# Will this change to a Trainium2 kernel pass its check?

The kernel runs 3 model parts in a row (fnetl, yuan, dsdec) on the 8 cores of one Trainium2 chip. It is written with Tile and Bass and kept as a source tree under src/, which a build step joins into one file. The check builds it, runs it in the instruction-level simulator with the race detector on, and compares the outputs with a reference. The source before the change passes.

## The change

~~~diff
--- a/src/common/plan.py
+++ b/src/common/plan.py
@@ -139,7 +139,7 @@
     "CTX": ("W6", 3808, (128, 512), bf),
     "OS0": ("W7", 0, (128, 8, 24), bf),
     "OS1": ("W7", 384, (128, 8, 24), bf),
-    "Y2T": ("W8", 0, (128, 16, 24), bf),
+    "Y2T": ("W8", 0, (128, 8, 24, 2), bf),
     "SG3": ("W9", 0, (128, 6, 24), bf),
     "GT3": ("W2", 0, (128, 2, 6, 24), f32),
     "FR0": ("F", 0, (128, 8, 192), bf),
@@ -147,8 +147,8 @@
     "FS0": ("W9", 576, (128, 8, 24), bf),
     "FS1": ("W9", 960, (128, 8, 24), bf),
     "HID3": ("W9", 1344, (128, 6, 24), bf),
-    "Y2R0": ("W11", 0, (128, 1024), bf),
-    "Y2R1": ("W11", 2048, (128, 1024), bf),
+    "Y2R0": ("W11", 0, (48, 512), bf),
+    "Y2R1": ("W11", 2048, (48, 512), bf),
     "QS": ("OUT", 0, (24, 1224), bf),
     "GQ": ("OUT", 2464, (24, 1224), bf),
     "KT": ("W13", 0, (128, 3), bf),
--- a/src/dsdec/stage_finish.py
+++ b/src/dsdec/stage_finish.py
@@ -1,26 +1,31 @@
 from concourse import mybir
 from src.dsdec.config import B, KD
 ADD, BF = mybir.AluOpType.add, mybir.dt.bfloat16
+HALF = KD // 2
 def run(kit):
     nc, a, pe, act, dve = kit.nc, kit.arena, kit.pe, kit.act, kit.dve
     with kit.section("dsdec_finish") as s:
         kit.fill(s, 4, 18)
+        y, full = a["Y2T"], []
         for part in range(2):
-            total, m = a.bank(part, 192), slice(KD // 2 * part, KD // 2 * part + KD // 2)
             own = a[f"FS{part}"][:].rearrange("p m t -> p (m t)")
             for r in range(8):
                 got = a[f"FR{part}"][:, r, :] if r else own
-                ins = nc.tensor.matmul(total, a["CB"][:, :128], got, start=r == 0, stop=r == 7)
-            pe.hold(nc.vector, pe.tick(ins))
-            n = dve.tick(nc.vector.tensor_tensor(a["Y2T"][:, m, :], total.rearrange("p (m t) -> p m t", m=KD // 2), a["X4"][:, m, :], ADD))
-            dve.hold(nc.tensor, n)
-            rows, out = a.bank(2 + part, 1024, rows=B, dtype=BF), a[f"Y2R{part}"][:B, :]
-            for j in range(8):
-                ins = nc.tensor.transpose(rows[:, 128 * j : 128 * j + 128], a["Y2T"][:, 8 * part + j, :], a["CB"][:, :128])
-            line, copy = (dve, nc.vector.tensor_copy) if part else (act, nc.scalar.copy)
+                ins = nc.tensor.matmul(a.bank(part, HALF * B), a["CB"][:, :128], got, start=r == 0, stop=r == 7)
+            full.append(pe.tick(ins))
+        for part in range(2):
+            total = a.bank(part, HALF * B).rearrange("p (m t) -> p m t", m=HALF)
+            pe.hold(nc.vector, full[part])
+            n = dve.tick(nc.vector.tensor_tensor(y[:, :, :, part], total, a["X4"][:, HALF * part : HALF * part + HALF, :], ADD))
+        dve.hold(nc.tensor, n)
+        for half, (line, copy) in enumerate(((act, nc.scalar.copy), (dve, nc.vector.tensor_copy))):
+            rows = a.bank(2 + half, 512, rows=2 * B, dtype=BF)
+            for j in range(4):
+                both = y[:, 4 * half + j].rearrange("p t h -> p (t h)")
+                ins = nc.tensor.transpose(rows[:, 128 * j : 128 * j + 128], both, a["CB"][:, :128])
             pe.hold(line.engine, pe.tick(ins))
-            line.tick(copy(out, rows))
-            s.ends(line, a[f"Y2R{part}"])
+            line.tick(copy(a[f"Y2R{half}"][:], rows))
+            s.ends(line, a[f"Y2R{half}"])
         s.last()
         s.ends(pe, *a.get("FR0", "FR1", "FS0", "FS1", "CB", "Y2T"))
         s.ends(dve, *a.get("X4", "Y2T"))
--- a/src/schedule.py
+++ b/src/schedule.py
@@ -84,7 +84,7 @@
         dsdec_ffn.run(kit)
         send(*sums)
     dsdec_finish.run(kit)
-    for part in range(2):
-        cols = slice(1024 * part, 1024 * part + 1024)
-        nc.sync.dma_start(kit.outs[2][:, cols], a[f"Y2R{part}"][:24, :])
+    out = kit.outs[2][:, :].rearrange("t (h j) -> (t h) j", h=2)
+    for half, engine in enumerate((nc.scalar, nc.sync)):
+        engine.dma_start(out[:, 512 * half : 512 * half + 512], a[f"Y2R{half}"][:])
 
~~~

## Review

The diff rewrites the store loop at the end of src/schedule.py, moving one of two output stores from nc.sync to nc.scalar. What stands before dsdec_finish.run there, and which engines issue the stores around it?

~~~text
$ cat -n src/schedule.py | sed -n '30,92p'
30	    dsdec(kit)
31	    assert not kit.stream.pending, kit.stream.pending[0].key
32	def halves(kit, name):
33	    return (gather(flat(kit.arena[f"{name}{part}"]), kit.arena[f"IN{part}"][:]) for part in range(2))
34	def scatter_parts(kit):
35	    return (scatter(kit.arena[f"OUT{part}"][:], kit.arena[f"SUM{part}"][:]) for part in range(2))
36	def store(kit, engine, out, rows):
37	    for _ in kit.exchange.on_root([engine.engine]):
38	        engine.dma_start(out, rows)
39	def fnetl(kit):
40	    a, exchange = kit.arena, kit.exchange
41	    stage_rows.run(kit, kit.nc.scalar.partition_id())
42	    exchange.send(*halves(kit, "X1B"))
43	    stage_ffn.run(kit)
44	    with exchange.over(*a.get("SUM0", "SUM1", "GZ", "RATEZ")):
45	        exchange.send(*scatter_parts(kit))
46	        prepare.turn_angles(kit, (4, 5))
47	        stage_norm.run(kit)
48	        exchange.send(gather(flat(a["ZR"]), a["GZ"][:]), gather(a["LNZ"][:, 40:80], a["RATEZ"][:]))
49	def yuan(kit):
50	    a, exchange, send = kit.arena, kit.exchange, kit.exchange.send
51	    with exchange.over(*a.get("SUM0", "SUM1", "IN0", "IN1", "RATE")):
52	        stage_attention.run(kit)
53	        send(*scatter_parts(kit))
54	        stage_cache.turn(kit, 1, fill=10)
55	        yuan_norm.run(kit)
56	        exchange.start(*halves(kit, "H2T"), gather(a["LNR"][:, 80:120], a["RATE"][:]))
57	        stage_cache.turn(kit, 0)
58	        exchange.arrive(block=True)
59	    yuan_ffn.first(kit)
60	    send(to_root(a["Y0R"][:80, :], a["Y0G"][:], lambda r: a["Y0G"][:, r, :]))
61	    store(kit, kit.nc.gpsimd, kit.outs[0][:, :].rearrange("(r p) f -> p r f", r=8), a["Y0G"][:])
62	    yuan_ffn.run(kit)
63	    last_rows = [gather(flat(a[f"P24{part}"]), a[f"GX{part}"][:]) for part in range(2)]
64	    rows = [scatter(a[f"OUT{part}"][:], a[f"IN{part}"][:]) for part in range(2)]
65	    send(*(x for pair in zip(last_rows, rows) for x in pair))
66	def dsdec(kit):
67	    nc, a, send = kit.nc, kit.arena, kit.exchange.send
68	    stage_cache.run(kit)
69	    stage_queries.first(kit)
70	    stage_queries.run(kit)
71	    send(scatter_tokens(a["QS"][:], a["GQ"][:]))
72	    stage_attend.run(kit)
73	    kit.tc.no_sync_barrier()
74	    send(*(scatter_rows(a["CTX"][32 * b : 32 * b + 16, :], a["GC"][8 * b : 8 * b + 8]) for b in range(3)))
75	    stage_out.run(kit)
76	    rows = to_root(a["Y1R"][:], a["Y1G"][:], lambda r: a["Y1G"][:, r, :])
77	    sums = [to_root(flat(a[f"FS{h}"]), a[f"FR{h}"][:], lambda r, h=h: a[f"FR{h}"][:, r, :], own=False) for h in range(2)]
78	    products = [gather(flat(a[f"OS{h}"]), a[f"GO{h}"][:]) for h in range(2)]
79	    with kit.exchange.over(*a.get("GO0", "GO1", "Y1G"), *(part.dst for part in sums)):
80	        kit.exchange.start(*products)
81	        stage_finish.run(kit)
82	        send(rows)
83	        store(kit, nc.sync, kit.outs[1][:, :].rearrange("(r p) (h f) -> (p h) r f", r=8, h=2), a["Y1G"][:])
84	        dsdec_ffn.run(kit)
85	        send(*sums)
86	    dsdec_finish.run(kit)
87	    for part in range(2):
88	        cols = slice(1024 * part, 1024 * part + 1024)
89	        nc.sync.dma_start(kit.outs[2][:, cols], a[f"Y2R{part}"][:24, :])
~~~

Lines 86-89 show dsdec_finish.run is followed by two nc.sync stores, with store(kit, nc.sync, ...) at line 83 ahead; line 85 sends FS. The diff relies on s.ends to release Y2R to those stores. What do ends and last in kit.section do about waits?

~~~text
$ cat -n src/common/section.py | sed -n '1,70p'
1	class Section:
2	    def __init__(self, kit, name):
3	        self.kit, self.done = kit, {}
4	        self.guard = kit.tc.tile_critical(name=name, done=self.done)
5	    def __enter__(self):
6	        for line in self.kit.lines:
7	            line.n = 0
8	        self.kit.arena.touched.clear()
9	        self.kit.arena.used.clear()
10	        self.kit.stream.enter(self)
11	        self.guard.__enter__()
12	        return self
13	    def ends(self, line, *tensors):
14	        self.at(line.sem, line.n, tensors)
15	    def ends_all(self, *lines):
16	        for line in lines:
17	            self.ends(line, *(self.kit.arena.banks[i] for i in sorted(self.kit.arena.touched)))
18	    def at(self, sem, value, tensors):
19	        self.done.setdefault((sem, value), []).extend(t[:] for t in tensors)
20	    def last(self):
21	        for line in self.kit.lines:
22	            if line.n:
23	                line.chain()
24	                line.tick(line.engine.nop())
25	                self.at(line.sem, line.n, ())
26	    def __exit__(self, *exc):
27	        self.kit.stream.close()
28	        listed = {t.name for tensors in self.done.values() for t in tensors}
29	        missing = {name for name in self.kit.arena.used if self.kit.arena.placed[name].name not in listed}
30	        assert exc[0] or not missing, f"done= leaves out {sorted(missing)}: the section would drain"
31	        for line in self.kit.lines:
32	            assert exc[0] or not line.n or (line.sem, line.n) in self.done, "last() is missing"
33	        return self.guard.__exit__(*exc)
~~~

section.py lines 13-26 show ends records the line's count as of the call, last adds a chained nop per line with a count, and __enter__ at 6-7 resets line.n. What follows the diff's hunk in src/dsdec/stage_finish.py, where banks are closed?

~~~text
$ cat -n src/dsdec/stage_finish.py | sed -n '1,40p'
1	from concourse import mybir
2	from src.dsdec.config import B, KD
3	ADD, BF = mybir.AluOpType.add, mybir.dt.bfloat16
4	def run(kit):
5	    nc, a, pe, act, dve = kit.nc, kit.arena, kit.pe, kit.act, kit.dve
6	    with kit.section("dsdec_finish") as s:
7	        kit.fill(s, 4, 18)
8	        for part in range(2):
9	            total, m = a.bank(part, 192), slice(KD // 2 * part, KD // 2 * part + KD // 2)
10	            own = a[f"FS{part}"][:].rearrange("p m t -> p (m t)")
11	            for r in range(8):
12	                got = a[f"FR{part}"][:, r, :] if r else own
13	                ins = nc.tensor.matmul(total, a["CB"][:, :128], got, start=r == 0, stop=r == 7)
14	            pe.hold(nc.vector, pe.tick(ins))
15	            n = dve.tick(nc.vector.tensor_tensor(a["Y2T"][:, m, :], total.rearrange("p (m t) -> p m t", m=KD // 2), a["X4"][:, m, :], ADD))
16	            dve.hold(nc.tensor, n)
17	            rows, out = a.bank(2 + part, 1024, rows=B, dtype=BF), a[f"Y2R{part}"][:B, :]
18	            for j in range(8):
19	                ins = nc.tensor.transpose(rows[:, 128 * j : 128 * j + 128], a["Y2T"][:, 8 * part + j, :], a["CB"][:, :128])
20	            line, copy = (dve, nc.vector.tensor_copy) if part else (act, nc.scalar.copy)
21	            pe.hold(line.engine, pe.tick(ins))
22	            line.tick(copy(out, rows))
23	            s.ends(line, a[f"Y2R{part}"])
24	        s.last()
25	        s.ends(pe, *a.get("FR0", "FR1", "FS0", "FS1", "CB", "Y2T"))
26	        s.ends(dve, *a.get("X4", "Y2T"))
27	        s.ends_all(pe, act, dve)
~~~

The diff uses kit.fill, a.bank, pe.hold, dve.tick and chained line counts, whose meaning decides the ordering of matmul, add and transpose. Where in src/ are bank, hold, tick, chain, fill and the arena get functions defined?

~~~text
$ grep -rnE 'def (bank|hold|tick|chain|fill|get|__getitem__|start|arrive|send|over|on_root|ends|last|close|enter|step|place)\b|Y2R|Y2T|"W11"|"W8"' src
src/schedule.py:89:        nc.sync.dma_start(kit.outs[2][:, cols], a[f"Y2R{part}"][:24, :])
src/common/norm.py:4:def over(ap, blocks):
src/common/section.py:13:    def ends(self, line, *tensors):
src/common/section.py:20:    def last(self):
src/common/kit.py:20:    def fill(self, s, bank, count):
src/common/arena.py:18:    def __getitem__(self, name):
src/common/arena.py:28:    def get(self, *names):
src/common/arena.py:30:    def bank(self, i, cols, *, rows=128, at=0, dtype=mybir.dt.float32):
src/common/lines.py:6:    def tick(self, instruction):
src/common/lines.py:10:    def hold(self, engine, count=None):
src/common/lines.py:12:    def chain(self):
src/common/stream.py:17:    def enter(self, section):
src/common/stream.py:37:    def start(self, load):
src/common/stream.py:47:    def close(self):
src/common/stream.py:54:    def hold(self, engine, *keys):
src/common/plan.py:17:    "W8": 1280,
src/common/plan.py:19:    "W11": 4096,
src/common/plan.py:51:    "Y0R": ("W11", 2048, (128, 1024), bf),
src/common/plan.py:62:    "Y0T": ("W8", 0, (128, 8, 80), bf),
src/common/plan.py:99:    "Y1T": ("W8", 0, (128, 8, 40, 2), bf),
src/common/plan.py:101:    "Y1R": ("W11", 0, (80, 1024), bf),
src/common/plan.py:102:    "XM": ("W11", 0, (128, 16, 24), bf),
src/common/plan.py:142:    "Y2T": ("W8", 0, (128, 16, 24), bf),
src/common/plan.py:150:    "Y2R0": ("W11", 0, (128, 1024), bf),
src/common/plan.py:151:    "Y2R1": ("W11", 2048, (128, 1024), bf),
src/common/fold.py:4:def start(kit, bank, residual):
src/common/exchange.py:27:    def over(self, *outs, rooted=False):
src/common/exchange.py:34:    def send(self, *parts):
src/common/exchange.py:44:    def start(self, *parts):
src/common/exchange.py:50:    def arrive(self, *, block=False):
src/common/exchange.py:65:    def on_root(self, engines):
src/build.py:181:    def place(name):
src/dsdec/stage_finish.py:15:            n = dve.tick(nc.vector.tensor_tensor(a["Y2T"][:, m, :], total.rearrange("p (m t) -> p m t", m=KD // 2), a["X4"][:, m, :], ADD))
src/dsdec/stage_finish.py:17:            rows, out = a.bank(2 + part, 1024, rows=B, dtype=BF), a[f"Y2R{part}"][:B, :]
src/dsdec/stage_finish.py:19:                ins = nc.tensor.transpose(rows[:, 128 * j : 128 * j + 128], a["Y2T"][:, 8 * part + j, :], a["CB"][:, :128])
src/dsdec/stage_finish.py:23:            s.ends(line, a[f"Y2R{part}"])
src/dsdec/stage_finish.py:25:        s.ends(pe, *a.get("FR0", "FR1", "FS0", "FS1", "CB", "Y2T"))
src/dsdec/stage_finish.py:26:        s.ends(dve, *a.get("X4", "Y2T"))
src/dsdec/stage_queries.py:13:    def enter(self, s, part):
~~~

The grep placed Y1R, XM and Y2R0 at offset 0 of W11 and Y1T, Y0T, Y2T in W8 (plan.py 62, 99-102, 142, 150). Hazards now open: shared bytes of W11 and W8, bank reuse with interleaved parts, scalar's store racing its own copy, counts, blocked queues. How does arena.py, where __getitem__ and bank are defined, place tiles?

~~~text
$ cat -n src/common/arena.py | sed -n '1,60p'
1	from concourse import mybir
2	from src.common.plan import PLACES, REGIONS
3	BANK = 512
4	SIZE = {mybir.dt.bfloat16: 2, mybir.dt.float32: 4}
5	class Arena:
6	    def __init__(self, nc):
7	        self.nc, self.placed = nc, {}
8	        total = sum(REGIONS.values())
9	        nc.alloc_sbuf_tensor("arena", [128, total], mybir.dt.uint8, align_bytes=64)
10	        base = nc.sbuf_base - total
11	        self.start = {}
12	        for name, size in REGIONS.items():
13	            self.start[name] = base
14	            base += size
15	        self.touched = set()
16	        self.used = set()
17	        self.banks = [nc.alloc_psum_tensor(f"bank{i}", [128, BANK], mybir.dt.float32) for i in range(8)]
18	    def __getitem__(self, name):
19	        self.used.add(name)
20	        if name not in self.placed:
21	            region, offset, shape, dtype = PLACES[name]
22	            size = SIZE[dtype]
23	            for n in shape[1:]:
24	                size *= n
25	            assert offset + size <= REGIONS[region], (name, offset + size, REGIONS[region])
26	            self.placed[name] = self.nc.alloc_sbuf_tensor_at(name, list(shape), dtype, offset=self.start[region] + offset)
27	        return self.placed[name]
28	    def get(self, *names):
29	        return [self[name] for name in names]
30	    def bank(self, i, cols, *, rows=128, at=0, dtype=mybir.dt.float32):
31	        self.touched.add(i)
32	        whole = self.banks[i][:]
33	        return (whole if dtype == mybir.dt.float32 else whole.bitcast(dtype))[:rows, at : at + cols]
~~~

The same grep pointed to src/common/lines.py lines 6, 10 and 12 for tick, hold and chain. The counts full[0], full[1] and n in the diff are decided there: what does each line of lines.py do with the count and the semaphore?

~~~text
$ grep -rnE . src/common/lines.py
1:class Line:
2:    def __init__(self, tc, engine, name):
3:        self.engine = engine
4:        self.sem = tc.alloc_semaphore(f"line_{name}")
5:        self.n = 0
6:    def tick(self, instruction):
7:        instruction.then_inc(self.sem, 1)
8:        self.n += 1
9:        return self.n
10:    def hold(self, engine, count=None):
11:        engine.wait_ge(self.sem, self.n if count is None else count)
12:    def chain(self):
13:        self.engine.wait_ge(self.sem, self.n)
~~~

The grep pointed to src/common/exchange.py lines 27-65 for over, send, start, arrive and on_root, which stand ahead of dsdec_finish in schedule.py lines 79-86. Which engines and semaphores do those use?

~~~text
$ cat -n src/common/exchange.py | sed -n '1,80p'
1	from contextlib import contextmanager
2	from typing import NamedTuple
3	from concourse import mybir
4	from concourse.libnrt import PhysicalAddress, get_dma_mask_from_physical, logical_to_physical_core_id
5	CORES = [list(range(8))]
6	ARMS = 128
7	class Part(NamedTuple):
8	    src: object
9	    dst: object
10	    form: dict
11	    slot: object = None
12	    own: bool = True
13	def gather(src, dst):
14	    return Part(src, dst, dict(repeat="R p f -> S p R f"))
15	def scatter(src, dst):
16	    return Part(src, dst, dict(rearrange="R p S f -> S p R f"))
17	def scatter_tokens(src, dst):
18	    return Part(src, dst, dict(rearrange="R (S b) c -> S (b R) c"))
19	def scatter_rows(src, dst):
20	    return Part(src, dst, dict(rearrange="R (S h) c -> S R h c"))
21	def to_root(src, dst, slot, own=True):
22	    return Part(src, dst, {}, slot, own)
23	class Exchange:
24	    def __init__(self, tc):
25	        self.tc, self.opened, self.sems, self.under_way = tc, None, [], []
26	    @contextmanager
27	    def over(self, *outs, rooted=False):
28	        outs = [out[:] for out in outs]
29	        with self.tc.collective(replica_groups=CORES, shared_outs=outs, sems=len(outs), alternate_barrier_sems=rooted) as cc:
30	            self.opened, self.sems = cc, list(cc.sems)
31	            yield
32	            assert not self.sems and not self.under_way, f"{len(self.sems)} sends are missing"
33	            self.opened = None
34	    def send(self, *parts):
35	        rooted = [part for part in parts if part.slot]
36	        if not self.opened:
37	            with self.over(*(part.dst for part in parts), rooted=len(rooted) == len(parts)):
38	                return self.send(*parts)
39	        self.start(*(part for part in parts if not part.slot))
40	        self.arrive(block=bool(rooted))
41	        if rooted:
42	            self._to_root([(part, self.sems.pop(0)) for part in rooted])
43	        self.tc.no_sync_barrier()
44	    def start(self, *parts):
45	        for part in parts:
46	            arrived = self.sems.pop(0)
47	            step = self.opened.remote_dma_broadcast_einops(part.dst, part.src, remote_sem=arrived, **part.form)
48	            self.under_way.append((part.dst, arrived, step))
49	        self.tc.no_sync_barrier()
50	    def arrive(self, *, block=False):
51	        for dst, arrived, step in self.under_way:
52	            self.opened.wait_inc(arrived, step, acquire=[dst], block_collective=block)
53	        self.under_way = []
54	    def _to_root(self, parts):
55	        cc = self.opened
56	        for arm in self.tc.SwitchCoreId([mybir.EngineType.Pool], n=ARMS):
57	            rank, root = place_of(arm)
58	            engines = get_dma_mask_from_physical(int(arm), root.phys)
59	            for part, arrived in parts:
60	                if rank or part.own:
61	                    cc.remote_dma(part.slot(rank), part.src, remote_sem=arrived, pid=root.pnc, routing_id=root.rid, dma_engine_mask=engines)
62	            if rank == 0:
63	                for part, arrived in parts:
64	                    cc.wait_inc(arrived, sum(masks_to_root(arm)[0 if part.own else 1 :]), acquire=[part.dst])
65	    def on_root(self, engines):
66	        for arm in self.tc.SwitchCoreId(engines, n=ARMS):
67	            if place_of(arm)[0] == 0:
68	                yield arm
69	def place_of(arm):
70	    rank = arm.logical % 8
71	    return rank, PhysicalAddress.from_phys(logical_to_physical_core_id(arm.logical - rank, arm.node_id_4))
72	def masks_to_root(arm):
73	    cores = [logical_to_physical_core_id(arm.logical + r, arm.node_id_4) for r in range(8)]
74	    return [get_dma_mask_from_physical(core, int(arm)).bit_count() for core in cores]
~~~

lines.py 6-13 show that tick adds one increment of the line's semaphore and raises n by 1, and that hold is a wait_ge on a count; arena.py 26 gives fixed addresses. Still open is Y2R0, which is copied and stored by scalar. How does the library use tile_critical's done?

~~~text
$ grep -rnE 'tile_critical|\bdone\b' lib/concourse
(library or docs, not printed)
~~~

The grep did not itself show the mechanism, yet it pointed to tile_rust.pyi lines 849-854, where tile_critical takes done as a dict from pairs of semaphore and count to lists of APs. Does its description say how a same-engine consumer, such as the scalar DMA of Y2R0, is made to wait?

~~~text
$ cat -n lib/concourse/tile_rust.pyi | sed -n '845,924p'
(library or docs, not printed)
~~~

Lines 849-855 give the signature of tile_critical with no text on same-engine consumers, so that question stays open. Does a page of docs/ say how done pairs are waited on by later accesses, a DMA issued by the same engine included?

~~~text
$ grep -rnE 'done=|same engine|same-engine' docs
(library or docs, not printed)
~~~

The grep pointed to docs/trainium-docs/programming-models/02-tile.md lines 118-170: listed tiles are finished when their keys are reached. Y2T is listed under pe and dve, Y2R under act or dve. What does that page say a section must satisfy, and how are later accesses by an engine of the body treated?

~~~text
$ cat -n docs/trainium-docs/programming-models/02-tile.md | sed -n '116,172p'
(library or docs, not printed)
~~~

Page lines 143-144, 153-154 and 157 answer: what comes after the section and depends on how the body used a tile in done= is held until that tile's listed value, tensors that alloc_sbuf_tensor_at placed on shared bytes under different names are ordered at the edges as aliases, counts start at entry. Still open: W11 and W8 neighbours, the fill's bank, KD and B, integer-indexed 4-D tiles. What do the defining lines and Y1T's users show?

~~~text
$ grep -rnE '"(W8|W11)"|"(X4|CB|FS[01]|FR[01])": |"Y1T"|Y1R|"XM"|scalar\.dma_start|outs\[2\]|bank\(bank|KD\b.* = |\bB\b.* = |y\[:, ' src
src/schedule.py:76:    rows = to_root(a["Y1R"][:], a["Y1G"][:], lambda r: a["Y1G"][:, r, :])
src/schedule.py:89:        nc.sync.dma_start(kit.outs[2][:, cols], a[f"Y2R{part}"][:24, :])
src/common/evacuate.py:11:            outs.append(a.bank(banks[m % len(banks)], 8 * tokens))
src/common/kit.py:23:            ins = nc.tensor.matmul(self.arena.bank(bank, 256), zero[:, :128], zero[:], start=True, stop=True)
src/common/constants.py:52:    turned = a.bank(bank, ROWS, dtype=mybir.dt.bfloat16)
src/common/plan.py:17:    "W8": 1280,
src/common/plan.py:19:    "W11": 4096,
src/common/plan.py:24:    "CB": ("K", 0, (128, 444), bf),
src/common/plan.py:51:    "Y0R": ("W11", 2048, (128, 1024), bf),
src/common/plan.py:62:    "Y0T": ("W8", 0, (128, 8, 80), bf),
src/common/plan.py:99:    "Y1T": ("W8", 0, (128, 8, 40, 2), bf),
src/common/plan.py:101:    "Y1R": ("W11", 0, (80, 1024), bf),
src/common/plan.py:102:    "XM": ("W11", 0, (128, 16, 24), bf),
src/common/plan.py:133:    "X4": ("W1", 0, (128, 16, 24), f32),
src/common/plan.py:142:    "Y2T": ("W8", 0, (128, 16, 24), bf),
src/common/plan.py:145:    "FR0": ("F", 0, (128, 8, 192), bf),
src/common/plan.py:146:    "FR1": ("F", 3072, (128, 8, 192), bf),
src/common/plan.py:147:    "FS0": ("W9", 576, (128, 8, 24), bf),
src/common/plan.py:148:    "FS1": ("W9", 960, (128, 8, 24), bf),
src/common/plan.py:150:    "Y2R0": ("W11", 0, (128, 1024), bf),
src/common/plan.py:151:    "Y2R1": ("W11", 2048, (128, 1024), bf),
src/common/fold.py:6:    kit.nc.tensor.matmul(kit.arena.bank(bank, 320), identity, residual, start=True, stop=False)
src/common/fold.py:10:        ins = nc.tensor.matmul(a.bank(bank, 320), a["CB"][:, :128], got[:, r, :], start=first and r == 0, stop=r == 7)
src/fnetl/config.py:3:KD, KT = D // 128, T // 128
src/fnetl/stage_ffn.py:61:                    a.bank(bank, HALF), a["WD1"][:, k, cols(m)], a["H1"][:, k, HALF * h : HALF * h + HALF],
src/fnetl/stage_ffn.py:66:        rows = [a.bank(bank, HALF).rearrange("p (s t) -> p s t", s=4) for bank in banks]
src/fnetl/dft.py:26:                a.bank(bank, 160, at=at), a["X"][:, i, cols(m)], ctt[:, i, :],
src/fnetl/dft.py:35:        both = a.bank(bank, 160 * blocks).rearrange("p (m c t) -> p m c t", m=blocks, c=2)
src/dsdec/config.py:1:B, D, HEADS, LATENT, TURNED, PAST = 24, 2048, 16, 512, 64, 1024
src/dsdec/config.py:3:KD = D // 128
src/dsdec/stage_cache.py:15:        out = a.bank(banks[n % len(banks)], width, rows=rows, dtype=BF)
src/dsdec/stage_ffn.py:22:        gates, ups = ([a.bank(bank, 3 * B).rearrange("p (m t) -> p m t", m=3) for bank in banks] for banks in ((1, 6), (2, 7)))
src/dsdec/stage_attend.py:11:        turned = a.bank(banks[head], (KC + 1) * B, dtype=BF).rearrange("p (k t) -> p k t", t=B)
src/dsdec/new_token.py:28:    out = a.bank(bank, B, rows=64, dtype=BF)
src/yuan/config.py:3:KD = D // 128
src/yuan/project.py:40:        out = kit.arena.bank(bank, len(TT))
src/yuan/project.py:64:        out = kit.arena.bank(bank, 256, rows=count, at=at)
src/yuan/project.py:74:        ins = scaled(kit.arena["V"][:count, i, :], kit.arena.bank(bank, 256, rows=count, at=at), self.column[:count, i : i + 1])
src/yuan/stage_ffn.py:10:    gate, up = (kit.arena.bank(bank, T) for bank in BANKS[m % 4])
src/yuan/stage_ffn.py:79:            dve.tick(nc.vector.tensor_tensor(a[f"P24{part}"][:], late, a["XM"][:, 8 * part : 8 * part + 8, :], mybir.AluOpType.add))
(51 lines in all)
~~~

The grep answered most: X4 lies in W1, CB in K, FR in F, FS in W9, so none of these shares W11 or W8; fill line 23 uses the bank it is given, 4. Lines using Y1T's last index were cut off, so integer indexing of a 4-D tile was not shown. Does the changed kernel pass?

## Verdict

1. The change puts Y2T in order (m, t, half), transposes 48 columns at a time, writes Y2R as 48 rows of 512, and moves one store to scalar.
2. Values: Y2T[p, m, t, h] holds feature 1024h + 128m + p, as KD is 16. Transposing gives row 2t + h, column 128m + p, which is the (t h) j view of outs[2]; half selects columns 512·half onward. This matches the old result.
3. Body order: lines.py 6-13 wait on counts. Each add awaits the count of its own half's last matmul, both adds give dve 2, which PE awaits before any transpose; act and dve each await the last transpose of the rows they copy. Banks 0-3 are apart, fill has bank 4 (kit.py 23). No wait points backward.
4. Memory: Y2T remains 768 bytes of W8's 1280. Y2R0 takes W11 bytes 0-1024, Y2R1 2048-3072. XM and Y1R share bytes with Y2R0, and arena.py 26 places each under its own name with alloc_sbuf_tensor_at, so Tile orders accesses to them at the section's edges as aliases (02-tile.md 153-154). The body's other operands lie in K, F, W9 and W1.
5. The largest risk is scalar's store overtaking scalar's own copy. s.ends lists Y2R0 at act 1 and Y2R1 at dve 3, and by 02-tile.md 153 Tile holds what comes after the section and depends on how the body used a tile in done= until that tile's listed value. It closes on that text; the compiled wait was not seen.
6. Queue: scalar's store is the last instruction the kernel issues on scalar, so nothing on that engine waits behind it. Integer indexing of the 4-D tile stays unshown, likely fine.

Forecast: passes.

## The check

~~~text
tile_stack_fnetl_yuan_dsdec.py: 39 modules, 1974 lines
Relative error of output 0 in the simulator: 2.731e-03
Relative error of output 1 in the simulator: 6.042e-03
Relative error of output 2 in the simulator: 7.195e-03
1 passed
~~~

## What the pass rests on

The changed kernel passed, with relative error 7.195e-03 on output 2. The dve count n=2 before the transposes is now what covers both interleaved halves of Y2T. Which lines of the simulator raise the conflict message and the race, so that the way of failing at count 1 can be told?

~~~text
$ grep -rnE 'potentially conflicting|RaceCondition|def check_race|def .*race' lib/concourse
(library or docs, not printed)
~~~

Those lines placed the race classes in race_detector.pyi 41-54 but did not show where the conflict message is raised, so which report comes first stays open. PE's hold at dve count n is lowered by one. Does the check fail, and with a race or with a read of another tensor's bytes?

The wait dve.hold(nc.tensor, n) with n=2 lets PE transpose Y2T only after both adds. In the changed layout each 48-column transpose reads the bytes of both halves, so the count of the first add covers just half of what is read. With n - 1 nothing orders the second add, which writes y[:, :, :, 1] on DVE, before the transposes on PE. The read can then meet unwritten odd elements, or bytes last written through another tensor in W8.

~~~diff
--- a/src/dsdec/stage_finish.py
+++ b/src/dsdec/stage_finish.py
@@ -17,7 +17,7 @@
             total = a.bank(part, HALF * B).rearrange("p (m t) -> p m t", m=HALF)
             pe.hold(nc.vector, full[part])
             n = dve.tick(nc.vector.tensor_tensor(y[:, :, :, part], total, a["X4"][:, HALF * part : HALF * part + HALF, :], ADD))
-        dve.hold(nc.tensor, n)
+        dve.hold(nc.tensor, n - 1)
         for half, (line, copy) in enumerate(((act, nc.scalar.copy), (dve, nc.vector.tensor_copy))):
             rows = a.bank(2 + half, 512, rows=2 * B, dtype=BF)
             for j in range(4):
~~~

The build should succeed and the run should fail, likely with a RaceCondition on Y2T between DVE's second add and a PE transpose; a conflict message naming an older tensor in W8 is the less likely report.

~~~text
tile_stack_fnetl_yuan_dsdec.py: 39 modules, 1974 lines
E   concourse.bass_interp.WorkerRaceCondition: Worker process crashed during simulation: 2 (exit code 1), 3 (exit code 1), 4 (exit code 1), 5 (exit code 1), 6 (exit code 1), 7 (exit code 1), 8 (exit code 1)
E   Worker 2 raised bass_rust.RaceCondition: Single-core race (core 1)
E   WRITE(timed_kernel/Y2T_3877) without proper synchronization with prior op READ(timed_kernel/Y2T_3877) which is PE instruction #1797, but this WRITE is only synchronized with PE instructions through #1796.
E   Prior Instruction I-3899 :  PE Matmult wait:S[line_dve]>=194 out=[dt.bfloat16@bank2_set:[[1024, 48], [1, 128]]] in=[dt.bfloat16@timed_kernel/CB_172_set:[[444, 128], [1, 128]], dt.bfloat16@timed_kernel/Y2T_3877_set:[[384, 128], [1, 48]]] start_tensor_calc=True stop_tensor_calc=True is_transpose=True tile_size=(128, 64) tile_position=(0, 0)  layer=timed_kernel
E   Current Instruction I-3897 : DVE TensorTensor wait:S[line_pe]>=179 out=[dt.bfloat16@timed_kernel/Y2T_3877_set+1:[[384, 128], [2, 192]]] in=[dt.float32@bank1_set:[[512, 128], [1, 192]], dt.float32@timed_kernel/X4_3293_set+192:[[384, 128], [1, 192]]] op=AluOpType.add  update:S[line_dve]++1 layer=timed_kernel
E   Prior READ AP: PhysicalAccessPattern(ap=[[384, 128], [1, 48]], offset=0, dtype=dt.bfloat16, dynamic_ap_info=None, memref='timed_kernel/Y2T_3877', memsetref='timed_kernel/Y2T_3877_set', shape_register=None, bass_ap=None)
E   Current WRITE AP: PhysicalAccessPattern(ap=[[384, 128], [2, 192]], offset=1, dtype=dt.bfloat16, dynamic_ap_info=None, memref='timed_kernel/Y2T_3877', memsetref='timed_kernel/Y2T_3877_set', shape_register=None, bass_ap=None)
E   Shadow view of prior READ:2397
E   Shadow view of current WRITE:2409
E   Prior Instruction Traceback:
E     File "test_sim_stack_fnetl_yuan_dsdec.py", line 1161, in test_tile_stack_fnetl_yuan_dsdec
E       _rtest()
E     File "test_sim_stack_fnetl_yuan_dsdec.py", line 867, in test_tile_stack_fnetl_yuan_dsdec
E       _ret = tile_stack_fnetl_yuan_dsdec_kernel(tc, ins, outs)
E     File "src/main.py:5, in tile_stack_fnetl_yuan_dsdec_kernel
E       schedule__run(tc, ins, outs)
E     File "src/schedule.py:30, in schedule__run
E       schedule__dsdec(kit)
E     File "src/schedule.py:86, in schedule__dsdec
E       dsdec_stage_finish__run(kit)
E     File "src/dsdec/stage_finish.py:25, in dsdec_stage_finish__run
E       ins = nc.tensor.transpose(rows[:, 128 * j : 128 * j + 128], both, a["CB"][:, :128])
E   Current Instruction Traceback:
E     File "test_sim_stack_fnetl_yuan_dsdec.py", line 1161, in test_tile_stack_fnetl_yuan_dsdec
E       _rtest()
E     File "test_sim_stack_fnetl_yuan_dsdec.py", line 867, in test_tile_stack_fnetl_yuan_dsdec
E       _ret = tile_stack_fnetl_yuan_dsdec_kernel(tc, ins, outs)
E     File "src/main.py:5, in tile_stack_fnetl_yuan_dsdec_kernel
E       schedule__run(tc, ins, outs)
E     File "src/schedule.py:30, in schedule__run
E       schedule__dsdec(kit)
E     File "src/schedule.py:86, in schedule__dsdec
E       dsdec_stage_finish__run(kit)
E     File "src/dsdec/stage_finish.py:19, in dsdec_stage_finish__run
E       n = dve.tick(nc.vector.tensor_tensor(y[:, :, :, part], total, a["X4"][:, dsdec_stage_finish__HALF * part : dsdec_stage_finish__HALF * part + dsdec_stage_finish__HALF, :], dsdec_stage_finish__ADD))
E   caused by RuntimeError: in instruction I-3897: OpDebugInfo(OpDebugInfoData { op_name: None, tensorizer_id: None, filename: Some("tile_stack_fnetl_yuan_dsdec.py"), lineno: Some(1050), bass_funcname: Some("dsdec_stage_finish__run"), kernel_name: Some("test_tile_stack_fnetl_yuan_dsdec:timed_kernel"), 
E   (The other workers' errors are in this exception's `raised`, and on stderr.)
1 failed
~~~

## Why

In src/dsdec/stage_finish.py the changed layout interleaves the two halves of Y2T, so each transpose on PE reads 48 adjacent elements per partition, written by both DVE adds. Both adds precede the single dve.hold(nc.tensor, n), and n is the second add's count on line_dve. With that wait the changed kernel passed. With n - 1 the build went through, but Worker 2 raised a RaceCondition: the second add's write at offset 1, stride 2, was not ordered with a PE transpose's read of Y2T. The runs do not isolate the scalar engine's store of Y2R0 or the sharing of W11. In this section, before and after the change, the transposes of Y2T held where PE waited for the last add writing the elements they read; in the changed layout, one count lower failed.

Read before the verdict: src/schedule.py:30-92, src/common/section.py:1-70, src/dsdec/stage_finish.py:1-40, src/common/arena.py:1-60, src/common/exchange.py:1-80, lib/concourse/tile_rust.pyi:845-924, docs/trainium-docs/programming-models/02-tile.md:116-172.
